# Will this change to a Trainium2 kernel pass its check?

The kernel runs 4 model parts in a row (deberta, fastc, griffin, zamba) on the 8 cores of one Trainium2 chip. It is written with Tile and Bass and kept as a source tree under src/, which a build step joins into one file. The check builds it, runs it in the instruction-level simulator with the race detector on, and compares the outputs with a reference. The source before the change passes.

## The change

~~~diff
--- a/src/common/sems.py
+++ b/src/common/sems.py
@@ -1,5 +1,5 @@
 from types import SimpleNamespace
-COUNTS = {"pe": 7, "act": 5, "dve": 7, "pool": 4}
+COUNTS = {"pe": 7, "act": 5, "dve": 8, "pool": 4}
 NORM = {"tallied": ("dve", 3), "rooted": ("pool", 0), "shifted": ("dve", 4), "centred_d": ("dve", 5), "centred_a": ("act", 3),
         "flipped": ("pe", 5), "fed_d": ("dve", 6), "fed_a": ("act", 4)}
 class Sems:
--- a/src/schedule.py
+++ b/src/schedule.py
@@ -117,46 +117,47 @@
 def zamba(g):
     z, sp = g.zamba, g.nc.sync
     g.nc.gpsimd.memset(z.raw[:, :, 0:3], 0.0)
-    with Exchange(g.tc, [*gr_sends.parts_outs(g, 0), *za_sends.enter_outs(g), *gr_sends.parts_outs(g, 1), gr_sends.y2(g, 0), *de_sends.rows_outs(g)]) as x:
+    outs = [*gr_sends.parts_outs(g, 0), *za_sends.enter_outs(g), *gr_sends.parts_outs(g, 1), gr_sends.y2(g, 0), *de_sends.rows_outs(g), gr_sends.y2(g, 1)]
+    with Exchange(g.tc, outs) as x:
         gr_mlp.wide(g, 0)
         gr_mlp.narrow(g, 0)
         gr_sends.parts(g, x, 0, 0)
         gr_mlp.wide(g, 1, za_load.Join(g, 31, range(0, 2), 1))
-        gr_mlp.narrow(g, 1, za_load.Join(g, 31, range(2, 4), 2))
         gr_mlp.add_up(g, 0)
         za_sends.features(g, x, 1)
         za_enter.squares(g, g.griffin.yt0)
         za_sends.squares(g, x, 2, z.sums)
         gr_mlp.by_rows(g, 0)
+        gr_mlp.narrow(g, 1, za_load.Join(g, 31, range(2, 4), 2))
         tables.fetch(g, ACT.Softplus)
+        za_load.finish_join(g, 31)
+        gr_sends.features(g, x, 0, 4)
         gr_sends.parts(g, x, 1, 3)
-        gr_sends.features(g, x, 0, 4)
         de_sends.rows(g, x, 5)
-    za_load.finish_join(g, 31)
-    za_load.join(g, 29)
-    stream.sent(g, 8.0)
-    za_close.residual(g)
-    stream.feed(g, 32, 33)
-    store(g, 2, slice(0, 256))
-    for i in range(2):
-        store(g, i, slice(0, 768))
-    za_enter.run(g, gr_mlp.Sum(g, 1, 3, 6, 3))
-    za_mix.run(g)
-    with Exchange(g.tc, [*za_sends.outs_outs(g), *za_sends.close_outs(g), gr_sends.y2(g, 1)]) as x:
+        stream.sent(g, 8.0)
+        za_close.residual(g)
+        stream.feed(g, 32, 33)
+        store(g, 2, slice(0, 256))
+        for i in range(2):
+            store(g, i, slice(0, 768))
+        za_enter.run(g, gr_mlp.Sum(g, 1, 3, 6, 3), za_load.Join(g, 29, range(4), 4, 6))
+        za_mix.run(g)
+        gr_mlp.by_rows(g, 1)
+        gr_sends.features(g, x, 1, 6)
+    with Exchange(g.tc, [*za_sends.outs_outs(g), *za_sends.close_outs(g)]) as x:
         za_close.project(g, 0)
         za_sends.outs(g, x, 0, 1)
         za_close.squares(g)
         za_sends.squares(g, x, 0, z.sums2)
         za_close.project(g, 1)
         za_sends.outs(g, x, 1, 2)
-        gr_mlp.by_rows(g, 1)
-        gr_sends.features(g, x, 1, 6)
         za_close.root(g)
         for n in range(3):
             za_close.finish(g, n)
             za_sends.columns(g, x, n, 3 + n)
-    store(g, 2, slice(256, 512))
-    for (q, cols, _), y in zip(za_close.PARTS, z.all_y):
+    for n, ((q, cols, _), y) in enumerate(zip(za_close.PARTS, z.all_y)):
         out = g.outs[3][q * 128 : (q + 1) * 128, :].rearrange("p (r c) -> p r c", r=8)
         sp.dma_start(out=out[:, :, cols], in_=y[:])
+        if n == 0:
+            store(g, 2, slice(256, 512))
 
--- a/src/zamba/enter.py
+++ b/src/zamba/enter.py
@@ -24,7 +24,7 @@
     dve.tensor_scalar(root, root, 1.0 / width, eps, ALU.mult, ALU.add).then_inc(added, 1)
     pool.wait_ge(added, 2)
     pool.tensor_tensor(root, root, g.c.root[:].to_broadcast([128, 2]), ALU.pow).then_inc(rooted, 1)
-def run(g, aside):
+def run(g, aside, join):
     nc, z, arena = g.nc, g.zamba, g.arena
     made, swept, spreads, timed, linked, turned = g.sem.pe[:6]
     curved, softened, faded = g.sem.act[:3]
@@ -48,7 +48,7 @@
         (faded, HEADS): [z.fade[:]],
         (turned, HEADS): [g.c.eye[:]],
         (valued, 2 * HEADS): [z.v[:], z.by[:], *arena.held(4, 5)],
-    } | aside.done()
+    } | aside.done() | join.done()
     with g.tc.tile_critical(name="za_in", done=done):
         clock.keep(g, 7, 8)
         for n in range(3):
@@ -63,7 +63,11 @@
             if n <= BLOCKS:
                 sweep(g, n - 1, swept, scaled, curved)
             if n + 3 <= BLOCKS + HEADS:
+                if n + 3 == BLOCKS + 1:
+                    nc.tensor.wait_ge(join.joined, 4)
                 make(g, n + 3, slots, made, scaled)
+            if n <= 4:
+                join.chunk(n - 1)
             if n == 3:
                 steps(g, softened, stepped, timed)
             if n == 4:
--- a/src/zamba/load.py
+++ b/src/zamba/load.py
@@ -55,10 +55,11 @@
         dve.wait_ge(joined, 2)
         dve.tensor_tensor(z.w_dt[:], z.raw_dt[:, 0:K, :], z.raw_dt[:, K:, :], ALU.add).then_inc(joined, 1)
 class Join:
-    def __init__(self, g, n, chunks=range(4), first=0):
+    def __init__(self, g, n, chunks=range(4), on_act=0, on_dve=None):
         self.g, self.n, self.width, self.half = g, n, *((512, n - W_Z) if n < W_U else (U_COLS, n - W_U))
         self.chunks = chunks
-        self.scaled_b, (self.scaled_a, self.joined) = g.sem.act[first], g.sem.dve[first : first + 2]
+        first = on_act if on_dve is None else on_dve
+        self.scaled_b, (self.scaled_a, self.joined) = g.sem.act[on_act], g.sem.dve[first : first + 2]
     def chunk(self, i):
         nc, z, w, k = self.g.nc, self.g.zamba, stream.slot(self.g, self.n), self.chunks[i]
         part = lambda side: w[:, (side * 4 + k) * self.width : (side * 4 + k + 1) * self.width]
~~~

## Review

Nothing has been printed yet beyond the change itself, which moves joins, stores and an exchange boundary in zamba of src/schedule.py. What is the full order in src/schedule.py around the function zamba, and what precedes and follows it?

~~~text
$ cat -n src/schedule.py | sed -n '84,163p'
84	    tables.fetch(g, ACT.Gelu_apprx_tanh)
85	    with Exchange(g.tc, gr_sends.u_outs(g) + fc_sends.rows_outs(g)) as x:
86	        fc_close.run(g)
87	        gr_enter.scale(g)
88	        gr_enter.run(g)
89	        gr_sends.u_pieces(g, x)
90	        gr_enter.split(g)
91	        gr_sends.u_channels(g, x)
92	        fc_sends.rows(g, x, 7)
93	    gr_load.pack(g)
94	    stream.feed(g, 30, 30, 1)
95	    tables.fetch(g, ACT.Exp)
96	    za_load.prepare(g)
97	    gr_rows.residual(g)
98	    with Exchange(g.tc, gr_sends.mix_outs(g)) as x:
99	        gr_recur.run(g)
100	        gr_sends.mix(g, x)
101	    stream.sent(g, 1.0)
102	    stream.feed(g, 28, 28)
103	    za_load.join(g, 30)
104	    with Exchange(g.tc, gr_sends.rows_outs(g)) as x:
105	        gr_rows.run(g)
106	        gr_sends.rows(g, x)
107	    stream.sent(g, 5.0)
108	    tables.fetch(g, ACT.Gelu_apprx_tanh)
109	    stream.feed(g, 31, 31)
110	    stream.feed(g, 29, 29)
111	    za_load.join(g, 28)
112	def store(g, i, rows):
113	    y = g.y_all[i][:, :, :].rearrange("t r d -> t (r d)" if i == 2 else "r p f -> (r p) f")
114	    half = y.shape[1] // 2
115	    for cols in (slice(0, half), slice(half, 2 * half)):
116	        g.nc.sync.dma_start(out=g.outs[i][rows, cols], in_=y[rows, cols])
117	def zamba(g):
118	    z, sp = g.zamba, g.nc.sync
119	    g.nc.gpsimd.memset(z.raw[:, :, 0:3], 0.0)
120	    with Exchange(g.tc, [*gr_sends.parts_outs(g, 0), *za_sends.enter_outs(g), *gr_sends.parts_outs(g, 1), gr_sends.y2(g, 0), *de_sends.rows_outs(g)]) as x:
121	        gr_mlp.wide(g, 0)
122	        gr_mlp.narrow(g, 0)
123	        gr_sends.parts(g, x, 0, 0)
124	        gr_mlp.wide(g, 1, za_load.Join(g, 31, range(0, 2), 1))
125	        gr_mlp.narrow(g, 1, za_load.Join(g, 31, range(2, 4), 2))
126	        gr_mlp.add_up(g, 0)
127	        za_sends.features(g, x, 1)
128	        za_enter.squares(g, g.griffin.yt0)
129	        za_sends.squares(g, x, 2, z.sums)
130	        gr_mlp.by_rows(g, 0)
131	        tables.fetch(g, ACT.Softplus)
132	        gr_sends.parts(g, x, 1, 3)
133	        gr_sends.features(g, x, 0, 4)
134	        de_sends.rows(g, x, 5)
135	    za_load.finish_join(g, 31)
136	    za_load.join(g, 29)
137	    stream.sent(g, 8.0)
138	    za_close.residual(g)
139	    stream.feed(g, 32, 33)
140	    store(g, 2, slice(0, 256))
141	    for i in range(2):
142	        store(g, i, slice(0, 768))
143	    za_enter.run(g, gr_mlp.Sum(g, 1, 3, 6, 3))
144	    za_mix.run(g)
145	    with Exchange(g.tc, [*za_sends.outs_outs(g), *za_sends.close_outs(g), gr_sends.y2(g, 1)]) as x:
146	        za_close.project(g, 0)
147	        za_sends.outs(g, x, 0, 1)
148	        za_close.squares(g)
149	        za_sends.squares(g, x, 0, z.sums2)
150	        za_close.project(g, 1)
151	        za_sends.outs(g, x, 1, 2)
152	        gr_mlp.by_rows(g, 1)
153	        gr_sends.features(g, x, 1, 6)
154	        za_close.root(g)
155	        for n in range(3):
156	            za_close.finish(g, n)
157	            za_sends.columns(g, x, n, 3 + n)
158	    store(g, 2, slice(256, 512))
159	    for (q, cols, _), y in zip(za_close.PARTS, z.all_y):
160	        out = g.outs[3][q * 128 : (q + 1) * 128, :].rearrange("p (r c) -> p r c", r=8)
161	        sp.dma_start(out=out[:, :, cols], in_=y[:])
~~~

The change also adds an eighth vector-engine semaphore and alters Join. How does src/zamba/load.py build a join, and which waits and increments does each chunk issue?

~~~text
$ cat -n src/zamba/load.py | sed -n '1,80p'
1	import concourse.bass as bass
2	import numpy as np
3	from concourse import mybir
4	from src.common import stream, vectors
5	from src.common.arena import P
6	from src.common.stream import rows
7	from src.zamba.config import BLOCKS, GET, HEADS, K, PUT, TAPS, V
8	from src.zamba.plan import G_A, G_O, NCOLS, TAP, U_COLS, W_U, W_Z
9	ACT, ALU = mybir.ActivationFunctionType, mybir.AluOpType
10	def run(g):
11	    z, pid = g.zamba, g.c.pid
12	    w = lambda n: g.ins["zamba_" + n]
13	    items = [(z.rows[at : at + k, :], w(n)[:].rearrange("(k p) -> k p", p=P)) for at, n, k in ((G_A, "g_a", 2 * K), (G_O, "g_o", HEADS))]
14	    val = w("taps")[:, bass.ds(pid * 512, 512)].rearrange("j (b p) -> b j p", p=P)
15	    items += [(z.rows[TAP + 4 * b : TAP + 4 * b + TAPS, :], val[b]) for b in range(HEADS)]
16	    for e, b in enumerate((PUT, GET)):
17	        items += [(z.rows[TAP + 4 * b : TAP + 4 * b + TAPS, :], w("taps")[:, bass.ds(pid // 4 * P + (V + 256 * e), P)])]
18	    items += [(z.skip[:], w("skip")[:].unsqueeze(0).partition_broadcast(P))]
19	    items += [(z.head[:, i : i + 1], w(n)[:].unsqueeze(1)) for i, n in enumerate(("dt_bias", "a_log"))]
20	    items += [(z.tri[:], g.nc.inline_tensor(np.triu(np.ones((P, P), np.float32)), name="tri_c")[:, :])]
21	    items += [(z.raw_dt[:], rows(w("w_dt"), 0, 2 * K))]
22	    stream.bring(g, "za_small", g.sem.small[3], g.nc.sync, items)
23	def prepare(g):
24	    nc, z = g.nc, g.zamba
25	    dve, act = nc.vector, nc.scalar
26	    turned, raised = g.sem.pe[0], g.sem.act[0]
27	    listed, tapped, rated, joined = g.sem.dve[:4]
28	    cleared = g.sem.pool[0]
29	    done = {
30	        (turned, 1): [z.rows[:], g.c.eye[:]],
31	        (listed, 1): [z.cols[:], *g.arena.held(6)],
32	        (raised, 1): [],
33	        (tapped, BLOCKS * TAPS): [z.taps[:]],
34	        (rated, 3): [z.rate[:], z.head[:], z.sel[:], g.c.eye32[:]],
35	        (joined, 3): [z.raw_dt[:], z.w_dt[:], z.cols[:]],
36	        (cleared, 2): [z.ones[:], z.one[:]],
37	    }
38	    with g.tc.tile_critical(name="za_prepare", done=done):
39	        for t in (z.ones, z.one):
40	            nc.gpsimd.memset(t[:], 1.0).then_inc(cleared, 1)
41	        vectors.turn(g, z.rows, z.cols, NCOLS, 6, (turned, 1), listed)
42	        act.activation(z.rate[:, 1:2], z.head[:, 1:2], ACT.Exp).then_inc(raised, 1)
43	        dve.tensor_copy(z.rate[:, 0:1], z.head[:, 0:1]).then_inc(rated, 1)
44	        dve.tensor_copy(z.sel[:], g.c.eye32[0:HEADS, 0:HEADS].unsqueeze(2).to_broadcast([HEADS, HEADS, P])).then_inc(rated, 1)
45	        dve.wait_ge(raised, 1)
46	        dve.tensor_scalar(z.rate[:, 1:2], z.rate[:, 1:2], -1.0, None, ALU.mult).then_inc(rated, 1)
47	        dve.wait_ge(listed, 1)
48	        for b in range(BLOCKS):
49	            for j in range(TAPS):
50	                at = TAP + 4 * b + j
51	                dve.tensor_scalar(z.taps[:, b, j, :], g.c.eye[:], z.cols[:, at : at + 1], None, ALU.mult).then_inc(tapped, 1)
52	        for i in range(2):
53	            gain = z.cols[:, G_A + i * K : G_A + (i + 1) * K].unsqueeze(2).to_broadcast([P, K, HEADS])
54	            dve.tensor_tensor(z.raw_dt[:, i * K : (i + 1) * K, :], z.raw_dt[:, i * K : (i + 1) * K, :], gain, ALU.mult).then_inc(joined, 1)
55	        dve.wait_ge(joined, 2)
56	        dve.tensor_tensor(z.w_dt[:], z.raw_dt[:, 0:K, :], z.raw_dt[:, K:, :], ALU.add).then_inc(joined, 1)
57	class Join:
58	    def __init__(self, g, n, chunks=range(4), first=0):
59	        self.g, self.n, self.width, self.half = g, n, *((512, n - W_Z) if n < W_U else (U_COLS, n - W_U))
60	        self.chunks = chunks
61	        self.scaled_b, (self.scaled_a, self.joined) = g.sem.act[first], g.sem.dve[first : first + 2]
62	    def chunk(self, i):
63	        nc, z, w, k = self.g.nc, self.g.zamba, stream.slot(self.g, self.n), self.chunks[i]
64	        part = lambda side: w[:, (side * 4 + k) * self.width : (side * 4 + k + 1) * self.width]
65	        gain = lambda side: z.cols[:, G_A + side * K + 4 * self.half + k : G_A + side * K + 4 * self.half + k + 1]
66	        nc.scalar.activation(part(1), part(1), ACT.Copy, scale=gain(1)).then_inc(self.scaled_b, 1)
67	        nc.vector.tensor_scalar(part(0), part(0), gain(0), None, ALU.mult).then_inc(self.scaled_a, 1)
68	        nc.vector.wait_ge(self.scaled_a, i + 1)
69	        nc.vector.wait_ge(self.scaled_b, i + 1)
70	        nc.vector.tensor_tensor(part(0), part(0), part(1), ALU.add).then_inc(self.joined, 1)
71	    def done(self):
72	        count = len(self.chunks)
73	        return {(self.scaled_a, count): [], (self.scaled_b, count): [], (self.joined, count): [stream.slot(self.g, self.n)[:], self.g.zamba.cols[:]]}
74	def join(g, n):
75	    j = Join(g, n)
76	    with g.tc.tile_critical(name=f"za_join{n}", done=j.done()):
77	        for i in range(4):
78	            j.chunk(i)
79	    if n >= W_U:
80	        finish_join(g, n)
~~~

The change also puts join chunks inside the za_in critical section. Which waits, increments and slots does src/zamba/enter.py use in run?

~~~text
$ cat -n src/zamba/enter.py | sed -n '1,80p'
1	from concourse import mybir
2	from src.common import clock, stream
3	from src.zamba import links
4	from src.zamba.config import BLOCKS, EPS, GET, HEADS, IN, K, PUT, T, TAPS
5	from src.zamba.plan import U_COLS, W_U, W_Z
6	ACT, ALU, AXIS = mybir.ActivationFunctionType, mybir.AluOpType, mybir.AxisListType
7	ORDER = (PUT, GET, 0, 1, 2, 3)
8	def squares(g, yt):
9	    nc, z, bank = g.nc, g.zamba, g.arena.bank(4)[:, 0:2]
10	    squared, summed, filed = g.sem.act[0], g.sem.pe[0], g.sem.dve[0]
11	    done = {(squared, 1): [yt[:]], (summed, 1): [z.sq[:], z.ones[:]], (filed, 1): [z.sums[:], *g.arena.held(4)]}
12	    with g.tc.tile_critical(name="za_squares", done=done):
13	        nc.scalar.activation(z.sq[:], yt[:], ACT.Square).then_inc(squared, 1)
14	        nc.tensor.wait_ge(squared, 1)
15	        for q in range(2):
16	            last = nc.tensor.matmul(bank[:, q : q + 1], lhsT=z.sq[:, q * 128 : (q + 1) * 128], rhs=z.ones[:, 0:1], start=True, stop=True)
17	        last.then_inc(summed, 1)
18	        nc.vector.wait_ge(summed, 1)
19	        nc.vector.tensor_copy(z.sums[:], bank).then_inc(filed, 1)
20	def root_of(g, sums, root, width, eps, added, rooted):
21	    dve, pool = g.nc.vector, g.nc.gpsimd
22	    dve.tensor_reduce(root, sums.rearrange("p r q -> p q r"), AXIS.X, ALU.add).then_inc(added, 1)
23	    dve.wait_ge(added, 1)
24	    dve.tensor_scalar(root, root, 1.0 / width, eps, ALU.mult, ALU.add).then_inc(added, 1)
25	    pool.wait_ge(added, 2)
26	    pool.tensor_tensor(root, root, g.c.root[:].to_broadcast([128, 2]), ALU.pow).then_inc(rooted, 1)
27	def run(g, aside):
28	    nc, z, arena = g.nc, g.zamba, g.arena
29	    made, swept, spreads, timed, linked, turned = g.sem.pe[:6]
30	    curved, softened, faded = g.sem.act[:3]
31	    added, scaled, stepped, masked, gapped, valued = g.sem.dve[:6]
32	    rooted = g.sem.pool[0]
33	    slots = [stream.slot(g, n) for n in (W_U, W_U + 1, W_Z, W_Z + 1)]
34	    done = {
35	        (made, 1 + BLOCKS + HEADS): [z.h[:], z.w_dt[:], *(s[:] for s in slots)],
36	        (swept, BLOCKS): [z.raw[:], z.taps[:]],
37	        (spreads, 3): [z.ones[:], g.c.ones[:], z.sel[:], z.dt[:]],
38	        (curved, BLOCKS + 1): [z.u[:], z.gate[:]],
39	        (softened, 1): [z.rate[:]],
40	        (added, 5): [z.all_sums[:], z.root[:], z.diag[:]],
41	        (rooted, 1): [g.c.root[:]],
42	        (scaled, 1 + BLOCKS + HEADS): [z.scale[:], z.gate[:], *arena.held(0)],
43	        (timed, 1): [g.c.eye32[:]],
44	        (stepped, 3): [z.step[:], z.one[:]],
45	        (linked, 1): [],
46	        (masked, 3): [z.link[:], z.tri[:], *arena.held(2)],
47	        (gapped, 2 * HEADS): arena.held(6, 7),
48	        (faded, HEADS): [z.fade[:]],
49	        (turned, HEADS): [g.c.eye[:]],
50	        (valued, 2 * HEADS): [z.v[:], z.by[:], *arena.held(4, 5)],
51	    } | aside.done()
52	    with g.tc.tile_critical(name="za_in", done=done):
53	        clock.keep(g, 7, 8)
54	        for n in range(3):
55	            make(g, n, slots, made, scaled)
56	        scales(g, added, rooted, spreads)
57	        make(g, 3, slots, made, scaled)
58	        take(g, 0, made, scaled)
59	        nc.scalar.wait_ge(scaled, 1)
60	        nc.scalar.activation(z.dt[:, 0, :], z.dt[:, 0, :], ACT.Softplus, bias=z.rate[:, 0:1]).then_inc(softened, 1)
61	        for n in range(1, 1 + BLOCKS + HEADS):
62	            take(g, n, made, scaled)
63	            if n <= BLOCKS:
64	                sweep(g, n - 1, swept, scaled, curved)
65	            if n + 3 <= BLOCKS + HEADS:
66	                make(g, n + 3, slots, made, scaled)
67	            if n == 3:
68	                steps(g, softened, stepped, timed)
69	            if n == 4:
70	                links.links(g, curved, linked)
71	            if n == 6:
72	                by_position(g, timed, stepped)
73	                links.spread(g, stepped, spreads)
74	            if n == 7:
75	                links.mask(g, linked, masked)
76	            if n >= 8:
77	                links.gaps(g, n - 8, spreads, gapped)
78	                links.fade(g, n - 8, gapped, faded)
79	            if n >= 9:
80	                links.values(g, n - 9, curved, turned, valued)
~~~

The earlier lines gave run's list of semaphores: dve 0 to 5, act 0 to 2, pe 0 to 5, pool 0. Which helpers does src/zamba/enter.py end with, and which order do make, take and sweep put on each engine?

~~~text
$ cat -n src/zamba/enter.py | sed -n '81,160p'
81	        nc.tensor.wait_ge(masked, 3)
82	        aside.add()
83	        links.gaps(g, HEADS - 1, spreads, gapped)
84	        links.fade(g, HEADS - 1, gapped, faded)
85	        for h in range(HEADS):
86	            links.weigh_values(g, h, turned, valued)
87	            if h >= 2:
88	                continue
89	            links.values(g, h + 2, curved, turned, valued)
90	        nc.scalar.wait_ge(scaled, 1 + BLOCKS + HEADS)
91	        nc.scalar.activation(z.gate[:], z.gate[:], ACT.Silu).then_inc(curved, 1)
92	        aside.file()
93	def bank_of(g, n):
94	    return g.arena.bank((n - 1) % 3)[:, 0:T] if n else g.arena.bank(3)[0:HEADS, 0:T]
95	def make(g, n, slots, made, scaled):
96	    pe, z = g.nc.tensor, g.zamba
97	    if n >= 4:
98	        pe.wait_ge(scaled, n - 2)
99	    for k in range(K):
100	        if n == 0:
101	            w = z.w_dt[:, k, :]
102	        elif n <= BLOCKS:
103	            at = k % 4 * U_COLS + ORDER[n - 1] * 128
104	            w = slots[k // 4][:, at : at + 128]
105	        else:
106	            at = k % 4 * 512 + (n - 1 - BLOCKS) * 128
107	            w = slots[2 + k // 4][:, at : at + 128]
108	        last = pe.matmul(bank_of(g, n), lhsT=w, rhs=z.h[:, k, :], start=k == 0, stop=k == K - 1)
109	    last.then_inc(made, 1)
110	def take(g, n, made, scaled):
111	    dve, z = g.nc.vector, g.zamba
112	    scale = z.scale[:] if n else z.scale[0:HEADS, :]
113	    if n == 0:
114	        out = z.dt[:, 0, :]
115	    elif n <= BLOCKS:
116	        out = z.raw[:, ORDER[n - 1], 3:]
117	    else:
118	        out = z.gate[:, n - 1 - BLOCKS, :]
119	    dve.wait_ge(made, n + 1)
120	    dve.tensor_tensor(out, bank_of(g, n), scale, ALU.mult).then_inc(scaled, 1)
121	def scales(g, added, rooted, spreads):
122	    nc, z, bank = g.nc, g.zamba, g.arena.bank(6)[:, 0:T]
123	    root_of(g, z.all_sums[:], z.root[:], IN, EPS, added, rooted)
124	    nc.vector.wait_ge(rooted, 1)
125	    for q in range(2):
126	        nc.vector.tensor_scalar(z.diag[:, q, :], g.c.eye32[:], z.root[:, q : q + 1], None, ALU.mult).then_inc(added, 1)
127	    nc.tensor.wait_ge(added, 4)
128	    for q in range(2):
129	        last = nc.tensor.matmul(bank[:, q * 128 : (q + 1) * 128], lhsT=z.ones[:], rhs=z.diag[:, q, :], start=True, stop=True)
130	    last.then_inc(spreads, 1)
131	    nc.vector.wait_ge(spreads, 1)
132	    nc.vector.tensor_copy(z.scale[:], bank).then_inc(added, 1)
133	    nc.vector.wait_ge(added, 5)
134	def sweep(g, n, swept, scaled, curved):
135	    nc, z, b = g.nc, g.zamba, ORDER[n]
136	    out = g.arena.bank(4 + n % 2)[:, 0:T]
137	    nc.tensor.wait_ge(scaled, n + 2)
138	    if n >= 2:
139	        nc.tensor.wait_ge(curved, n - 1)
140	    for j in range(TAPS):
141	        last = nc.tensor.matmul(out, lhsT=z.taps[:, b, j, :], rhs=z.raw[:, b, j : j + T], start=j == 0, stop=j == TAPS - 1)
142	    last.then_inc(swept, 1)
143	    nc.scalar.wait_ge(swept, n + 1)
144	    nc.scalar.activation(z.u[:, b, :], out, ACT.Silu).then_inc(curved, 1)
145	def steps(g, softened, stepped, timed):
146	    nc, z, bank = g.nc, g.zamba, g.arena.bank(7)
147	    nc.vector.wait_ge(softened, 1)
148	    nc.vector.tensor_scalar(z.step[:], z.dt[:, 0, :], z.rate[:, 1:2], None, ALU.mult).then_inc(stepped, 1)
149	    nc.vector.wait_ge(stepped, 1)
150	    nc.vector.tensor_tensor_scan(z.dt[:, 1, :], z.one[:], z.step[:], 0.0, ALU.mult, ALU.add).then_inc(stepped, 1)
151	    nc.tensor.wait_ge(stepped, 2)
152	    for i in range(2):
153	        for q in range(2):
154	            at = (i * 2 + q) * HEADS
155	            last = nc.tensor.transpose(bank[:, at : at + HEADS], z.dt[:, i, q * 128 : (q + 1) * 128], g.c.eye32[0:HEADS, 0:HEADS])
156	    last.then_inc(timed, 1)
157	def by_position(g, timed, stepped):
158	    dve, z = g.nc.vector, g.zamba
159	    dve.wait_ge(timed, 1)
160	    dve.tensor_copy(z.by[:].rearrange("p i q h -> p (i q h)"), g.arena.bank(7)[:, 0 : 4 * HEADS]).then_inc(stepped, 1)
~~~

Sum(g, 1, 3, 6, 3) shares the za_in section with the new Join on act 4 and dve 6 and 7. Which semaphores and banks does Sum take, and how are wide, narrow, add_up and by_rows ordered?

~~~text
$ cat -n src/griffin/mlp.py | sed -n '1,80p'
1	from concourse import mybir
2	from src.common import clock, stream
3	from src.common.arena import BF16
4	from src.griffin.config import D, HALF, KD, KF, OWN, ROW_PIECES
5	from src.griffin.plan import W_DOWN, W_MLP
6	ACT, ALU = mybir.ActivationFunctionType, mybir.AluOpType
7	def wide(g, h, aside=None):
8	    nc, r, arena = g.nc, g.griffin, g.arena
9	    made, bent, met = g.sem.pe[0], g.sem.act[0], g.sem.dve[0]
10	    w, hid = stream.slot(g, W_MLP), (r.hid0, r.hid1)[h]
11	    done = {
12	        (made, 2 * KF): [*(t[:] for t in r.normed), w[:], *([g.c.ones[:], *arena.held(6)] if h == 0 else [])],
13	        (bent, KF): [],
14	        (met, KF): [hid[:], r.act[:], *arena.held(0, 2), *(arena.held(4, 5) if h == 0 else [])],
15	    } | (aside.done() if aside else {})
16	    with g.tc.tile_critical(name=f"gr_wide{h}", done=done):
17	        if h == 0:
18	            clock.keep(g, 6, 7)
19	            for piece in range(len(ROW_PIECES)):
20	                for f in range(KF):
21	                    widen(g, h, f, [piece], made)
22	        for f in range(KF):
23	            if h:
24	                if f >= 2:
25	                    nc.tensor.wait_ge(met, f - 1)
26	                widen(g, h, f, range(len(ROW_PIECES)), made)
27	            nc.scalar.wait_ge(made, 2 * f + 1)
28	            if f >= 2:
29	                nc.scalar.wait_ge(met, f - 1)
30	            nc.scalar.activation(r.act[:, f % 2, :], sum_of(g, h, f, 0), ACT.Gelu_apprx_tanh).then_inc(bent, 1)
31	            nc.vector.wait_ge(made, 2 * f + 2)
32	            nc.vector.wait_ge(bent, f + 1)
33	            nc.vector.tensor_tensor(hid[:, f, :], r.act[:, f % 2, :], sum_of(g, h, f, 1), ALU.mult).then_inc(met, 1)
34	            if aside and f:
35	                aside.chunk(f - 1)
36	def sum_of(g, h, f, i):
37	    return g.arena.bank((f if h == 0 else f % 2) * 2 + i)[:, 0:HALF]
38	def narrow(g, h, aside=None):
39	    nc, r, arena = g.nc, g.griffin, g.arena
40	    summed, moved, kept = g.sem.pe[1], g.sem.act[1], g.sem.dve[1]
41	    w, hid, part = stream.slot(g, W_DOWN), *((r.hid0, r.part0), (r.hid1, r.part1))[h]
42	    done = {
43	        (summed, KD): [hid[:], w[:]],
44	        (moved, KD // 2): [part[:], *arena.held(4, 6)],
45	        (kept, KD // 2): [part[:], *arena.held(5, 7)],
46	    } | (aside.done() if aside else {})
47	    with g.tc.tile_critical(name=f"gr_narrow{h}", done=done):
48	        for j in range(KD):
49	            out = arena.bank(4 + j % 4)[:, 0:HALF]
50	            engine, copy, sem = (nc.vector, nc.vector.tensor_copy, kept) if j % 2 else (nc.scalar, nc.scalar.copy, moved)
51	            if j >= 4:
52	                nc.tensor.wait_ge(sem, (j - 4) // 2 + 1)
53	            for f in range(KF):
54	                last = nc.tensor.matmul(out, lhsT=w[:, f * D + j * 128 : f * D + j * 128 + 128], rhs=hid[:, f, :], start=f == 0, stop=f == KF - 1)
55	            last.then_inc(summed, 1)
56	            engine.wait_ge(summed, j + 1)
57	            copy(part[:, j, :], out).then_inc(sem, 1)
58	        for i in range(len(aside.chunks) if aside else 0):
59	            aside.chunk(i)
60	def widen(g, h, f, pieces, made):
61	    pe, r, w = g.nc.tensor, g.griffin, stream.slot(g, W_MLP)
62	    for i in range(2):
63	        for piece in pieces:
64	            for k in ROW_PIECES[piece]:
65	                at, place = (i * KD + k) * 384 + f * 128, (k - ROW_PIECES[piece][0]) * OWN
66	                rows = r.normed[piece][:, 4 * h : 4 * h + 4, place : place + OWN]
67	                last = pe.matmul(sum_of(g, h, f, i), lhsT=w[:, at : at + 128], rhs=rows, start=k == 0, stop=k == KD - 1)
68	        if pieces[-1] == len(ROW_PIECES) - 1:
69	            last.then_inc(made, 1)
70	class Sum:
71	    def __init__(self, g, h, bank=0, on_pe=0, on_act=0):
72	        r = g.griffin
73	        self.g, self.h, self.bank, self.summed, self.filed = g, h, bank, g.sem.pe[on_pe], g.sem.act[on_act]
74	        self.parts, self.yt = ((r.parts0, r.yt0), (r.parts1, r.yt1))[h]
75	        self.total = g.arena.bank(bank)[:, 0:HALF]
76	    def add(self):
77	        pe, eye = self.g.nc.tensor, self.g.c.eye[:]
78	        pe.matmul(self.total, lhsT=eye, rhs=self.g.griffin.xts[:, 4 * self.h : 4 * self.h + 4, :], start=True, stop=False)
79	        for c in range(8):
80	            last = pe.matmul(self.total, lhsT=eye, rhs=self.parts[:, c, :], start=False, stop=c == 7)
~~~

Sum holds bank 3 with pe 6 and act 3, so it shares no index with the new join, which takes act 4 and dve 6 and 7. Which sections and sems do add_up and by_rows use?

~~~text
$ cat -n src/griffin/mlp.py | sed -n '76,125p'
76	    def add(self):
77	        pe, eye = self.g.nc.tensor, self.g.c.eye[:]
78	        pe.matmul(self.total, lhsT=eye, rhs=self.g.griffin.xts[:, 4 * self.h : 4 * self.h + 4, :], start=True, stop=False)
79	        for c in range(8):
80	            last = pe.matmul(self.total, lhsT=eye, rhs=self.parts[:, c, :], start=False, stop=c == 7)
81	        last.then_inc(self.summed, 1)
82	    def file(self):
83	        self.g.nc.scalar.wait_ge(self.summed, 1)
84	        self.g.nc.scalar.copy(self.yt[:], self.total).then_inc(self.filed, 1)
85	    def done(self):
86	        return {(self.summed, 1): [self.parts[:], self.g.griffin.xts[:], self.g.c.eye[:]], (self.filed, 1): [self.yt[:], *self.g.arena.held(self.bank)]}
87	def add_up(g, h):
88	    s = Sum(g, h)
89	    with g.tc.tile_critical(name=f"gr_sum{h}", done=s.done()):
90	        s.add()
91	        s.file()
92	def by_rows(g, h):
93	    nc, r, arena = g.nc, g.griffin, g.arena
94	    turned, written = g.sem.pe[1], g.sem.act[1]
95	    bank = arena.bank(2, BF16)[:, 0:HALF].rearrange("p (q d) -> p q d", q=2)
96	    yt, y = ((r.yt0, r.y0), (r.yt1, r.y1))[h]
97	    done = {(turned, 1): [yt[:], g.c.eye[:]], (written, 1): [y[:], *arena.held(2)]}
98	    with g.tc.tile_critical(name=f"gr_by_rows{h}", done=done):
99	        for q in range(2):
100	            last = nc.tensor.transpose(bank[:, q, :], yt[:, q * 128 : (q + 1) * 128], g.c.eye[:])
101	        last.then_inc(turned, 1)
102	        nc.scalar.wait_ge(turned, 1)
103	        nc.scalar.copy(y[:], bank).then_inc(written, 1)
~~~

The second exchange now lacks y2(g, 1) and the first one has it at the end. Which lines define Exchange, and which lines of src open it or allocate semaphores?

~~~text
$ grep -rnE 'class Exchange|with Exchange|import Exchange|alloc_semaphore' src
src/schedule.py:5:from src.common.exchange import Exchange
src/schedule.py:45:    with Exchange(g.tc, de_sends.heads_outs(g)) as x:
src/schedule.py:68:    with Exchange(g.tc, fc_sends.keys_outs(g)) as x:
src/schedule.py:85:    with Exchange(g.tc, gr_sends.u_outs(g) + fc_sends.rows_outs(g)) as x:
src/schedule.py:98:    with Exchange(g.tc, gr_sends.mix_outs(g)) as x:
src/schedule.py:104:    with Exchange(g.tc, gr_sends.rows_outs(g)) as x:
src/schedule.py:120:    with Exchange(g.tc, [*gr_sends.parts_outs(g, 0), *za_sends.enter_outs(g), *gr_sends.parts_outs(g, 1), gr_sends.y2(g, 0), *de_sends.rows_outs(g)]) as x:
src/schedule.py:145:    with Exchange(g.tc, [*za_sends.outs_outs(g), *za_sends.close_outs(g), gr_sends.y2(g, 1)]) as x:
src/common/stream.py:17:        landed=[tc.alloc_semaphore(f"landed{i}") for i in range(TURNS)],
src/common/stream.py:18:        freed=[tc.alloc_semaphore(f"freed{i}") for i in range(TURNS)],
src/common/stream.py:19:        calm=tc.alloc_semaphore("calm"),
src/common/exchange.py:2:class Exchange:
src/common/sems.py:8:            setattr(self, engine, [tc.alloc_semaphore(f"{engine}{i}") for i in range(count)])
src/common/sems.py:9:        self.small = [tc.alloc_semaphore(f"small{i}") for i in range(7)]
~~~

Src opens Exchange at seven places, and src/common/exchange.py line 2 defines it. How is each index used?

~~~text
$ grep -rnE '.*' src/common/exchange.py
1:GROUP = [list(range(8))]
2:class Exchange:
3:    def __init__(self, tc, outs):
4:        self.outs, self.context = outs, tc.collective(replica_groups=GROUP, shared_outs=list(outs), sems=len(outs))
5:    def __enter__(self):
6:        self.cc = self.context.__enter__()
7:        return self
8:    def __exit__(self, *error):
9:        return self.context.__exit__(*error)
10:    def scatter(self, i, src, pattern, view=None):
11:        self._send(i, src, view, rearrange=pattern)
12:    def gather(self, i, src, pattern, view=None):
13:        self._send(i, src, view, repeat=pattern)
14:    def _send(self, i, src, view, **pattern):
15:        out = self.outs[i] if view is None else view
16:        inc = self.cc.remote_dma_broadcast_einops(out, src, remote_sem=self.cc.sems[i], **pattern)
17:        self.cc.wait_inc(self.cc.sems[i], inc, acquire=[self.outs[i]])
~~~

The two exchanges now hold different sends. Which tiles and indexes do the griffin sends parts, features and y2 use?

~~~text
$ grep -rnE '.*' src/griffin/sends.py
1:from src.griffin.config import MAIN, Q, TAIL_AT
2:BLOCK = slice(0, MAIN)
3:def channels(g):
4:    r = g.griffin
5:    return [r.u_own[BLOCK, :, :], r.tail_u[TAIL_AT, :, :], r.side_own[BLOCK, :, :], r.tail_side[TAIL_AT, :, :]]
6:def u_outs(g):
7:    return [*(t[:] for t in g.griffin.us), *channels(g)]
8:def u_pieces(g, x):
9:    for piece, u in enumerate(g.griffin.uc):
10:        x.gather(piece, u[:].rearrange("p k t -> p (k t)"), "R p f -> S p R f")
11:def u_channels(g, x):
12:    r = g.griffin
13:    for n, src in enumerate((r.u_block, r.u_tail, r.side_block, r.side_tail)):
14:        out = channels(g)[n].rearrange_multi_partition("(q k) r t -> q k r t", q=Q)
15:        x.scatter(3 + n, src[:].rearrange_multi_partition("(s q) k t -> s q k t", s=8), "R S q k t -> S q k R t", out)
16:def mix_outs(g):
17:    return [g.griffin.mixr[:], g.griffin.tail_mixr[:]]
18:def mix(g, x):
19:    r = g.griffin
20:    for i, (src, out) in enumerate(((r.mix[BLOCK, :], r.mixr), (r.tail_mix[TAIL_AT, :], r.tail_mixr))):
21:        view = out[:].rearrange_multi_partition("(r q) k a -> r q k a", r=8)
22:        x.scatter(i, src.rearrange_multi_partition("(q k) (s a) -> q k s a", q=Q, s=8), "R q k S a -> S R q k a", view)
23:def rows_outs(g):
24:    return [*(t[:] for t in g.griffin.normed), g.griffin.xts[:]]
25:def rows(g, x):
26:    r = g.griffin
27:    for piece, t in enumerate(r.ht):
28:        x.gather(piece, t[:].rearrange("p k t -> p (k t)"), "R p f -> S p R f")
29:    x.scatter(len(r.ht), r.xt[:], "R p S a -> S p R a")
30:def parts_outs(g, h):
31:    return [(g.griffin.parts0, g.griffin.parts1)[h][:]]
32:def parts(g, x, h, i):
33:    x.scatter(i, (g.griffin.part0, g.griffin.part1)[h][:], "R p S t -> S p R t")
34:def y2(g, h):
35:    return g.y_all[2][:, :, :].rearrange("(h q p) r d -> h p q r d", h=2, p=128)[h]
36:def features(g, x, h, i):
37:    x.gather(i, (g.griffin.y0, g.griffin.y1)[h][:], "R p q d -> S p q R d")
~~~

The changed zamba function moves readers and writers across the exchange, so placement decides the shared bytes. Where does src/zamba/plan.py place each zamba tile?

~~~text
$ grep -rnE '.*' src/zamba/plan.py
1:import concourse.bass as bass
2:from src.common.arena import BF16, F32, P
3:from src.common.stream import rows
4:from src.zamba.config import BLOCKS, COLS, HEADS, K, T, TAPS, V
5:G_A, G_O, TAP = 0, 16, 20
6:U_COLS = 1024
7:NCOLS = TAP + TAPS * BLOCKS
8:W_Z, W_U, W_O = 28, 30, 32
9:CONSTS = {
10:    "rows": (0, [64, P], BF16),
11:    "cols": (256, [P, NCOLS], F32),
12:    "skip": (448, [P, HEADS], BF16),
13:    "head": (480, [HEADS, 2], BF16),
14:    "rate": (512, [HEADS, 2], F32),
15:    "raw_dt": (544, [P, 2 * K, HEADS], BF16),
16:    "w_dt": (672, [P, K, HEADS], BF16),
17:    "tri": (736, [P, P], F32),
18:    "ones": (1248, [P, P], F32),
19:    "sel": (1760, [HEADS, HEADS, P], F32),
20:    "one": (3808, [HEADS, T], F32),
21:    "taps": (4832, [P, BLOCKS, TAPS, P], BF16),
22:}
23:END = 10976
24:WORK = {
25:    "scale": (0, [P, T], F32),
26:    "sq": (1024, [P, T], F32),
27:    "sums": (2048, [P, 2], F32),
28:    "root": (65728, [P, 2], F32),
29:    "root2": (65760, [P, 2], F32),
30:    "all_sums": (65792, [P, 8, 2], F32),
31:    "diag": (2176, [P, 2, P], F32),
32:    "dt": (3200, [HEADS, 2, T], F32),
33:    "step": (5248, [HEADS, T], F32),
34:    "by": (6272, [P, 2, 2, HEADS], F32),
35:    "link": (6336, [P, T + 128], F32),
36:    "fade": (7872, [P, HEADS, T + 128], F32),
37:    "w": (14016, [P, 2, T + 128], BF16),
38:    "v": (15552, [P, HEADS, 2, P], BF16),
39:    "m": (18944, [P, 2, T], F32),
40:    "sq2": (20992, [P, HEADS, T], BF16),
(76 lines in all)
~~~

The first lines of src/zamba/plan.py gave scale at 0, sums at 2048 and sq2 at 20992. Where do the rest of its tiles lie, among them h, raw and gate?

~~~text
$ cat -n src/zamba/plan.py | sed -n '40,76p'
40	    "sq2": (20992, [P, HEADS, T], BF16),
41	    "mg0": (23040, [P, T], BF16),
42	    "mg1": (23552, [P, T], BF16),
43	    "mg2": (24064, [P, T], BF16),
44	    "mg3": (24576, [P, T], BF16),
45	    "x": (25088, [P, 2, COLS], BF16),
46	    "y0": (26112, [P, COLS], BF16),
47	    "y1": (26624, [P, COLS // 2], BF16),
48	    "y2": (26880, [P, COLS // 2], BF16),
49	    "sums2": (27136, [P, 2], F32),
50	    "all_sums2": (27168, [P, 8, 2], F32),
51	    "h": (29184, [P, 8, T], BF16),
52	    "all_y0": (29184, [P, 8, COLS], BF16),
53	    "all_y1": (33280, [P, 8, COLS // 2], BF16),
54	    "all_y2": (35328, [P, 8, COLS // 2], BF16),
55	    "raw": (33280, [P, BLOCKS, 3 + T], BF16),
56	    "u": (36416, [P, BLOCKS, T], BF16),
57	    "gate": (39488, [P, HEADS, T], BF16),
58	    "out0": (43296, [P, 8, COLS], BF16),
59	    "out1": (47392, [P, 8, COLS], BF16),
60	    "outs0": (51488, [P, 8, COLS], BF16),
61	    "outs1": (55584, [P, 8, COLS], BF16),
62	}
63	def pieces(z):
64	    z.y, z.all_y = [z.y0, z.y1, z.y2], [z.all_y0, z.all_y1, z.all_y2]
65	def loads(ins, pid):
66	    w = lambda n: ins["zamba_w_" + n]
67	    out = {}
68	    for h in range(2):
69	        out[W_Z + h] = [(i * 4 * 512, rows(w("z"), i * K + 4 * h, i * K + 4 * h + 4)) for i in range(2)]
70	        out[W_U + h] = []
71	        for i in range(2):
72	            part = rows(w("u"), i * K + 4 * h, i * K + 4 * h + 4)
73	            first = i * 4 * U_COLS
74	            out[W_U + h] += [(first, part[:, :, bass.ds(pid * 512, 512)], 0, U_COLS), (first + 512, part[:, :, V:], 0, U_COLS)]
75	        out[W_O + h] = [(0, rows(w("o"), 2 * h, 2 * h + 2))]
76	    return out
~~~

The griffin tiles parts1, yt1, y1 and hid1 now live in a changed order. Where do part1, parts1, yt1, y1, hid1 and the others lie in src/griffin/plan.py?

~~~text
$ cat -n src/griffin/plan.py | sed -n '40,87p'
40	    "xt": (13376, [P, KD, OWN], BF16),
41	    "act": (14848, [P, 2, 256], BF16),
42	    "hid0": (15872, [P, KF, 256], BF16),
43	    "hid1": (17408, [P, KF, 256], BF16),
44	    "us0": (15872, [P, 8, 4 * OWN_ROWS], BF16),
45	    "us1": (22016, [P, 8, 2 * OWN_ROWS], BF16),
46	    "us2": (25088, [P, 8, 4 * OWN_ROWS], BF16),
47	    "hs0": (20992, [P, 8, 2 * OWN], BF16),
48	    "hs1": (23040, [P, 8, 3 * OWN], BF16),
49	    "hs2": (26112, [P, 8, 3 * OWN], BF16),
50	    "u_own": (31232, [SIDE_BY_SIDE, 8, OWN_ROWS], BF16),
51	    "tail_u": (32768, [SIDE_BY_SIDE, 8, OWN_ROWS], BF16),
52	    "side_own": (34304, [SIDE_BY_SIDE, 8, OWN_ROWS], BF16),
53	    "tail_side": (35840, [SIDE_BY_SIDE, 8, OWN_ROWS], BF16),
54	    "mix": (37440, [P, T], BF16),
55	    "tail_mix": (38464, [SIDE_BY_SIDE, T], BF16),
56	    "th": (39488, [SIDE_BY_SIDE, T], F32),
57	    "xts": (41632, [P, 8, OWN], BF16),
58	    "taps": (43296, [P, CHUNKS, TAPS, P], BF16),
59	    "w_gate": (57024, [P, 2, CHUNKS, MAIN], BF16),
60	    "w_gate_tail": (61504, [P, CHUNKS, SIDE_BY_SIDE], BF16),
61	    "keep": (43296, [P, 2, T], F32),
62	    "gate": (47392, [P, 2, T], F32),
63	    "feed": (51488, [P, 2, T], F32),
64	    "part0": (43296, [P, KD, 256], BF16),
65	    "part1": (47392, [P, KD, 256], BF16),
66	    "parts0": (51488, [P, 8, 256], BF16),
67	    "parts1": (55584, [P, 8, 256], BF16),
68	    "yt0": (59680, [P, 256], BF16),
69	    "yt1": (60192, [P, 256], BF16),
70	    "y0": (42656, [P, 2, P], BF16),
71	    "y1": (27648, [P, 2, P], BF16),
72	}
73	def pieces(r):
74	    r.uc, r.us, r.ht, r.normed = [r.uc0, r.uc1, r.uc2], [r.us0, r.us1, r.us2], [r.ht0, r.ht1, r.ht2], [r.hs0, r.hs1, r.hs2]
75	def loads(ins):
76	    w = lambda n: ins["griffin_w_" + n]
77	    out = {}
78	    for first, n in ((W_U, "u"), (W_Y, "y")):
79	        for h in range(2):
80	            out[first + h] = [(0, rows(w(n), 4 * h, 4 * h + 4))]
81	    runs = lambda n: w(n)[:, :].rearrange("(p k) n -> p (k n)", k=CHUNKS)
82	    out[W_GATE] = [(i * CHUNKS * 160, runs(n)) for i, n in enumerate("ri")]
83	    for h in range(2):
84	        out[W_O + h] = [(k * D, runs("o")[:, (5 * h + k) * D : (5 * h + k + 1) * D]) for k in range(5)]
85	    out[W_MLP] = [(i * 8 * 384, rows(w("m" + n), 0, 8)) for i, n in enumerate(("gate", "up"))]
86	    out[W_DOWN] = [(0, rows(w("mdown"), 0, KF))]
87	    return out
~~~

Open points are the semaphore total and the body of tc.collective. Does the check bear out the closures by count and offset?

## Verdict

1. The change moves the join of load 29 into za_in, widens the first exchange through za_mix, and moves by_rows(1) and its send there.
2. Join before make: the separate section ordered slot 29. Now PE waits for joined at 4 before make(7). Chunks 0 to 2 stand ahead; chunk 3 follows take(4) and sweep(3), whose PE work precedes that wait. DVE needs only scaled_a and scaled_b at 4, so no cycle shows.
3. Semaphores: run uses act 0 to 2 and dve 0 to 5 (enter.py 30, 31), Sum pe 6 and act 3, the join act 4 and dve 6, 7. None coincide. The PE wait precedes the last made increment, so section completion covers it.
4. Memory: griffin y1 is 27648 to 28160; all_sums2 ends at 27232 and h starts at 29184. out0, out1, outs0 and outs1 still follow in the second exchange. parts1 is read before it opens.
5. y_all[2]: y2(1) writes rows 256 to 511, the early store reads 0 to 255, and the later store follows its wait_inc.
6. Open: the semaphore limit. It weighs most, but likely holds.

Forecast: passes.

## The check

~~~text
tile_stack_deberta_fastc_griffin_zamba.py: 48 modules, 2627 lines
Relative error of output 0 in the simulator: 3.128e-03
Relative error of output 1 in the simulator: 4.646e-03
Relative error of output 2 in the simulator: 7.547e-03
Relative error of output 3 in the simulator: 8.779e-03
1 passed
~~~

## What the pass rests on

The changed kernel passed, with relative errors of 3.128e-03 to 8.779e-03, which agrees with the closures. The new wait of the tensor engine on joined in run is the choice tested. Does the race detector report the read of slot 29 by make(7) once that wait is gone?

The wait for joined at 4 guards the first gate product, make(7), whose matmuls for k of 4 to 7 read slot 29. Without it, PE waits only for scaled at 5, which take(4) increments. Chunks 0 to 2 stand before take(4) on DVE, but chunk(3), issued at n equal to 4, stands behind it. The matmul for k of 7 should then read part(0) of piece 3 while DVE rescales and sums it. The later make(8) is covered by scaled at 6, behind chunk(3). The kernel should fail as a data race.

~~~diff
--- a/src/zamba/enter.py
+++ b/src/zamba/enter.py
@@ -63,8 +63,6 @@
             if n <= BLOCKS:
                 sweep(g, n - 1, swept, scaled, curved)
             if n + 3 <= BLOCKS + HEADS:
-                if n + 3 == BLOCKS + 1:
-                    nc.tensor.wait_ge(join.joined, 4)
                 make(g, n + 3, slots, made, scaled)
             if n <= 4:
                 join.chunk(n - 1)
~~~

Data race: the race detector raises RaceCondition on load29, between the PE matmul of make, line 108 before renumbering, and a DVE write of Join.chunk in src/zamba/load.py.

~~~text
tile_stack_deberta_fastc_griffin_zamba.py: 48 modules, 2625 lines
E   concourse.bass_interp.WorkerRaceCondition: Worker process crashed during simulation: 1 (exit code 1), 2 (exit code 1), 3 (exit code 1), 4 (exit code 1), 5 (exit code 1), 6 (exit code 1), 7 (exit code 1), 8 (exit code 1)
E   Worker 1 raised bass_rust.RaceCondition: Single-core race (core 0)
E   READ(timed_kernel/load29_123) without proper synchronization with prior op WRITE(timed_kernel/load29_123) which is DVE instruction #389, but this READ is only synchronized with DVE instructions through #388.
E   Prior Instruction I-3918 : DVE TensorScalarPtr out=[dt.bfloat16@timed_kernel/load29_123_set+1536:[[4096, 128], [1, 512]]] in=[dt.bfloat16@timed_kernel/load29_123_set+1536:[[4096, 128], [1, 512]], dt.float32@timed_kernel/za_cols_253_set+7:[[44, 128], [1, 1]]] op0=AluOpType.mult reverse0=False op1=AluOpType.bypass reverse1=False apply_transpose=False is_tensor_scalar_addr=False is_scalar_tensor_tensor=False is_tensor_tensor_scan=False negate_second_output=False  update:S[dve6]++1 layer=timed_kernel
E   Current Instruction I-3916 :  PE Matmult out=[dt.float32@pair0_set:[[1024, 128], [1, 256]]] in=[dt.bfloat16@timed_kernel/za_h_290_set+1792:[[2048, 128], [1, 256]], dt.bfloat16@timed_kernel/load29_123_set+1536:[[4096, 128], [1, 128]]] start_tensor_calc=False stop_tensor_calc=True tile_size=(128, 128) tile_position=(0, 0)  update:S[pe0]++1 layer=timed_kernel
E   Prior WRITE AP: PhysicalAccessPattern(ap=[[4096, 128], [1, 512]], offset=1536, dtype=dt.bfloat16, dynamic_ap_info=None, memref='timed_kernel/load29_123', memsetref='timed_kernel/load29_123_set', shape_register=None, bass_ap=None)
E   Current READ AP: PhysicalAccessPattern(ap=[[4096, 128], [1, 128]], offset=1536, dtype=dt.bfloat16, dynamic_ap_info=None, memref='timed_kernel/load29_123', memsetref='timed_kernel/load29_123_set', shape_register=None, bass_ap=None)
E   Shadow view of prior WRITE:2595
E   Shadow view of current READ:2606
E   Prior Instruction Traceback:
E     File "test_sim_stack_deberta_fastc_griffin_zamba.py", line 1161, in test_tile_stack_deberta_fastc_griffin_zamba
E       _rtest()
E     File "test_sim_stack_deberta_fastc_griffin_zamba.py", line 867, in test_tile_stack_deberta_fastc_griffin_zamba
E       _ret = tile_stack_deberta_fastc_griffin_zamba_kernel(tc, ins, outs)
E     File "src/main.py:26, in tile_stack_deberta_fastc_griffin_zamba_kernel
E       schedule__run(g)
E     File "src/schedule.py:40, in schedule__run
E       schedule__zamba(g)
E     File "src/schedule.py:143, in schedule__zamba
E       zamba_enter__run(g, griffin_mlp__Sum(g, 1, 3, 6, 3), zamba_load__Join(g, 29, range(4), 4, 6))
E     File "src/zamba/enter.py:68, in zamba_enter__run
E       join.chunk(n - 1)
E     File "src/zamba/load.py:68, in chunk
E       nc.vector.tensor_scalar(part(0), part(0), gain(0), None, zamba_load__ALU.mult).then_inc(self.scaled_a, 1)
E   Current Instruction Traceback:
E     File "test_sim_stack_deberta_fastc_griffin_zamba.py", line 1161, in test_tile_stack_deberta_fastc_griffin_zamba
E       _rtest()
E     File "test_sim_stack_deberta_fastc_griffin_zamba.py", line 867, in test_tile_stack_deberta_fastc_griffin_zamba
E       _ret = tile_stack_deberta_fastc_griffin_zamba_kernel(tc, ins, outs)
E     File "src/main.py:26, in tile_stack_deberta_fastc_griffin_zamba_kernel
E       schedule__run(g)
E     File "src/schedule.py:40, in schedule__run
E       schedule__zamba(g)
E     File "src/schedule.py:143, in schedule__zamba
E       zamba_enter__run(g, griffin_mlp__Sum(g, 1, 3, 6, 3), zamba_load__Join(g, 29, range(4), 4, 6))
E     File "src/zamba/enter.py:66, in zamba_enter__run
E       zamba_enter__make(g, n + 3, slots, made, scaled)
E     File "src/zamba/enter.py:110, in zamba_enter__make
E       last = pe.matmul(zamba_enter__bank_of(g, n), lhsT=w, rhs=z.h[:, k, :], start=k == 0, stop=k == zamba_config__K - 1)
E   caused by RuntimeError: in instruction I-3916: OpDebugInfo(OpDebugInfoData { op_name: None, tensorizer_id: None, filename: Some("tile_stack_deberta_fastc_griffin_zamba.py"), lineno: Some(2154), bass_funcname: Some("zamba_enter__make"), kernel_name: Some("test_tile_stack_deberta_fastc_griffin_zamba:timed_kernel"), 
E   (The other workers' errors are in this exception's `raised`, and on stderr.)
1 failed
~~~

## Why

In src/zamba/enter.py, PE waits for joined (dve 7) at 4 before make(7), the first product to read slot 29 (load29). In src/zamba/load.py, each chunk increments joined once, with its final sum. The changed kernel passed. With that wait removed, Worker 1 raised RaceCondition: the PE matmul at offset 1536 of load29 was synchronized with DVE through #388, while chunk(3)'s scaling write was #389. The remaining wait, scaled at 5, reached take(4), which stands before chunk(3) on DVE. The runs do not isolate the wider exchange, the send of y1 or the moved stores.

The read of load29 failed where its order on DVE stopped before the last chunk, and held where it came after all four chunks, by a separate earlier section or by the wait on joined.

Read before the verdict: src/schedule.py:84-163, src/zamba/load.py:1-80, src/zamba/enter.py:1-80, src/zamba/enter.py:81-160, src/griffin/mlp.py:1-80, src/griffin/mlp.py:76-125, src/zamba/plan.py:40-76, src/griffin/plan.py:40-87.
